# Will this change to a Trainium2 kernel pass its check?

The kernel runs 3 model parts in a row (sdxl, openelm, qwen317) on the 8 cores of one Trainium2 chip. It is written with Tile and Bass and kept as a source tree under src/, which a build step joins into one file. The check builds it, runs it in the instruction-level simulator with the race detector on, and compares the outputs with a reference. The source before the change passes.

## The change

~~~diff
--- a/src/openelm/plan.py
+++ b/src/openelm/plan.py
@@ -13,7 +13,7 @@
     ("e_wo", 53248, [128, 6, 1536], BF16, "s_ag", "e_attn"),
     ("e_wg", 71680, [128, 12, 448], BF16, "s_rs", "e_ffn"),
     ("e_wu", 82432, [128, 12, 448], BF16, "s_rs", "e_ffn"),
-    ("e_wdn", 93184, [128, 4, 1536], BF16, "e_ag", "e_ffn"),
+    ("e_wdn", 93184, [128, 4, 1536], BF16, "e_kv", "e_ffn"),
     ("e_tab", 207360, [96, 4, 5, 32], F32, "s_ffn", "e_in"),
     ("e_mask", 209920, [128, 256], BF16, "s_ffn", "e_attn"),
     ("permE", 210432, [128, 128], BF16, "setup", "q_in"),
--- a/src/qwen317/plan.py
+++ b/src/qwen317/plan.py
@@ -5,9 +5,9 @@
     "q_sum": [("sums", (2, 3), ()), ("spare", (4,), ())],
 }
 REGIONS = [
-    ("q_wg", 0, [128, 16, 768], BF16, "e_kv", "q_ffn"),
+    ("q_wg", 0, [128, 16, 768], BF16, "s_rs", "q_ffn"),
     ("q_wu", 24576, [128, 16, 768], BF16, "e_ag", "q_ffn"),
-    ("q_wdn", 105472, [128, 6, 2048], BF16, "e_rs", "q_ffn"),
+    ("q_wdn", 105472, [128, 6, 2048], BF16, "e_ag", "q_ffn"),
     ("pickQ", 211136, [128, 64], F32, "s_ffn", "q_sum"),
     ("q_hR", 147456, [128, 8, 192], BF16, "q_ag", "q_ffn"),
     ("q_rsR", 156672, [64, 8, 512], BF16, "q_rs", "q_sum"),
--- a/src/schedule.py
+++ b/src/schedule.py
@@ -25,7 +25,7 @@
         setup.load(k)
         attn.run(k)
         attn.exchange(k)
-        stream.go("wco1", "gate", "up", sent=["opS0", "opS1", "ckvS"])
+        stream.go("wco1", "gate", "up", sent=["opS0", "opS1a", "opS1b", "ckvS"])
         rows.run(k)
         ffn.gather(k)
         setup.burst(k, "small_tables", k.pool, tables.small_loads(k))
@@ -33,16 +33,15 @@
         ffn.run(k)
         ffn.exchange(k)
         hand_over.finish(k)
-        stream.go("e_up", sent=["rsS0", "rsS1", "rsS2", "rsS3a", "rsS3b"])
+        stream.go("e_up", "q_gate0", sent=["rsS0", "rsS1", "rsS2", "rsS3a", "rsS3b"])
         with e_qkv.exchange(k):
             hand_over.run(k)
-        stream.go("q_gate0", "q_gate1", sent=["e_kvS"])
+        stream.go("q_gate1", "e_down", sent=["e_kvS"])
         e_attn.run(k)
         e_ffn.gather(k)
-        stream.go("e_down", "q_up0", "q_up1", sent=["e_hS"])
+        stream.go("q_up0", "q_up1", "q_down0", sent=["e_hS"])
         with e_ffn.exchange(k):
             e_ffn.run(k)
-        stream.go("q_down0", sent=["e_rsS0", "e_rsS1a", "e_rsS1b"])
         q_intake.run(k)
         q_ffn.gather(k)
         q_intake.own_out(k)
--- a/src/sdxl/attn.py
+++ b/src/sdxl/attn.py
@@ -6,6 +6,8 @@
 from src.common.warm import warm
 from src.sdxl import cross_kv
 from src.sdxl.config import SLOTS
+CHUNKS = ((("opS0", 0, 0, 512), ("opS0", 512, 512, 512), ("opS0", 1024, 1024, 256)),
+          (("opS1a", 0, 0, 512), ("opS1a", 512, 512, 128), ("opS1b", 0, 640, 512), ("opS1b", 512, 1152, 128)))
 class Heads:
     def __init__(self, s):
         self.s = s
@@ -56,6 +58,8 @@
         heads = range(2 * i, 2 * i + m // 64)
         for hd in heads:
             s.pe.wait(*self.put[hd])
+        if i:
+            s.pe.wait(s.act, self.mixes[i - 1])
         mp = t.bank("attn", "mixed", i)[:, 0:256]
         for kt in range(4):
             v = (t["vo"], t["vr"])[kt // 2][:, kt % 2, :]
@@ -65,19 +69,18 @@
         self.mixed = s.pe.did(inst)
         order = lambda ap, axes: ap.rearrange(f"p ({axes}) -> p r m t", r=8, m=2)
         self.mixes[i] = s.act.take(s.pe, self.mixed, order(t["mixS"][0:m, i, :], "m r t"), order(mp[0:m, :], "r m t"))
-    def project(self, m, slots):
-        s, t, used = self.s, self.s.k.t, {}
-        for n, ps in enumerate(t.banks("attn", f"out{m}")):
-            a, width = 512 * n, min(512, 1280 - 512 * n)
+    def project(self, m, slots, only=range(4)):
+        s, t = self.s, self.s.k.t
+        for n, (ps, (name, at, a, width)) in enumerate(zip(t.banks("attn", f"out{m}"), CHUNKS[m])):
+            if n not in only:
+                continue
             for i in slots:
                 s.pe.wait(s.act, self.mixes[i])
                 rows = SLOTS[i]
                 inst = s.pe.eng.matmul(ps[:, 0:width], t["mixS"][0:rows, i, 128 * m:128 * m + 128], t["s_wo"][0:rows, i, a:a + width], start=i == 0, stop=i == 2)
             if slots[-1] == 2:
                 lane = (s.dve, s.act)[(n + m) % 2]
-                used[lane.name] = lane, lane.take(s.pe, s.pe.did(inst), t[f"opS{m}"][:, a:a + width], ps[:, 0:width])
-        for lane, n in used.values():
-            s.ready(lane, n, t[f"opS{m}"])
+                s.ready(lane, lane.take(s.pe, s.pe.did(inst), t[name][:, at:at + width], ps[:, 0:width]), t[name])
 def run(k):
     with section(k, "attn") as s:
         for lane in (s.act, s.dve):
@@ -92,19 +95,21 @@
             heads.scores(u)
             if u < 4:
                 warm(s, 1 + u % 2, "attn")
-            source.go((0, 0, 0, 0, 3, 3, 2, 3, 3, 2)[u])
+            source.go((0, 0, 0, 3, 3, 3, 2, 3, 2, 0)[u])
+            if u > 7:
+                heads.project(0, (0,), (u - 8,))
             heads.normalize(u - 1)
             heads.turn(u - 2)
             if u == 6:
                 heads.mix(0)
         heads.normalize(9)
         put = source.take()
-        warm(s, 3, "attn")
+        warm(s, 3, "attn", "idle")
         heads.turn(8)
         heads.mix(1)
         heads.turn(9)
         s.pe.wait(s.act, max(put, heads.exp[9]))
-        heads.project(0, (0,))
+        heads.project(0, (0,), (2,))
         heads.mix(2)
         heads.project(0, (1,))
         heads.project(0, (2,))
@@ -116,5 +121,5 @@
         s.finished(s.dve, "P", "PT", "st2", *k.pair)
 def exchange(k):
     t = k.t
-    send_groups(k, [(sums_to_owners(t["opR"], [(m, 0, t[f"opS{m}"]) for m in range(2)], 2), [t["opR"][:]]), cross_kv.sends(k)])
+    send_groups(k, [(sums_to_owners(t["opR"], [(0, 0, t["opS0"]), (1, 0, t["opS1a"]), (1, 640, t["opS1b"])], 2), [t["opR"][:]]), cross_kv.sends(k)])
 
--- a/src/sdxl/ffn.py
+++ b/src/sdxl/ffn.py
@@ -37,7 +37,7 @@
     t = k.t
     with section(k, "sdxl_ffn") as s:
         s.act.eng.preload_act_table(Act.Gelu_apprx_tanh)
-        warm(s, 18, "ffn")
+        warm(s, 22, "ffn")
         clear(s, t["y0R"])
         make_orders(s)
         tables.make(s)
--- a/src/sdxl/plan.py
+++ b/src/sdxl/plan.py
@@ -2,8 +2,8 @@
 BANKS = {
     "ln1": [("turned", (0, 1, 2), ()), ("vectors", (7,), ()), ("spare", (6,), ())],
     "qkv": [("spare", (6,), ()), ("k", (4, 5), ()), ("v", (7, 0), ()), ("q", (1, 2), ()), ("last", (3,), ()), ("mem", (4, 5), ("k",))],
-    "attn": [("scores", (0, 1), ()), ("turned", (2, 3), ()), ("mixed", (4, 5, 4), ()), ("spare", (7,), ()), ("product", (6,), ()),
-             ("out0", (0, 1, 7), ("scores", "spare")), ("out1", (3, 5, 6), ("turned", "mixed", "product")), ("idle", (2,), ("turned",))],
+    "attn": [("scores", (0, 1), ()), ("turned", (2, 3), ()), ("mixed", (4, 4, 4), ()), ("spare", (7,), ()), ("product", (6,), ()),
+             ("out0", (5, 7, 6), ("product", "spare")), ("out1", (0, 1, 3, 2), ("scores", "turned")), ("idle", (4,), ("mixed",))],
     "rows": [("sums", (0, 1), ()), ("spread", (2, 3, 4, 5), ()), ("vectors", (7,), ()), ("small", (2,), ("spread",)),
              ("turned", (3, 2), ("spread", "small")), ("spare", (6,), ())],
     "cross": [("keys_turned", (7, 6), ()), ("queries", (4, 5, 7), ("keys_turned",)), ("scores", (0, 1, 2), ()),
@@ -17,7 +17,8 @@
     ("s_wv", 12800, [128, 10, 320], BF16, "setup", "s_self"),
     ("s_wckv", 19200, [128, 2, 16, 160], BF16, "setup", "s_self"),
     ("s_wo", 29440, [128, 3, 1280], BF16, "setup", "s_self"),
-    *((f"opS{m}", 47360 + 2560 * m, [128, 1280], BF16, "s_self", "s_mix") for m in range(2)),
+    ("opS0", 47360, [128, 1280], BF16, "s_self", "s_mix"),
+    *((f"opS1{c}", 49920 + 1280 * i, [128, 640], BF16, "s_self", "s_mix") for i, c in enumerate("ab")),
     ("s_wcq", 60160, [128, 10, 1280], BF16, "setup", "s_cq"),
     ("s_wco", 85760, [128, 10, 1280], BF16, "setup", "s_rows"),
     ("s_wg", 0, [128, 10, 640], BF16, "s_mix", "s_ffn"),
~~~

## Review

The diff rewrites the projection and the chunk sends of the attention section in src/sdxl/attn.py, and its bank plan in src/sdxl/plan.py. This look asks which waits guard each bank that the scores, turn, mix and project steps write on the tensor engine before the change.

~~~text
$ cat -n src/sdxl/attn.py | sed -n '1,80p'
1	from src.common.arena import BF16
2	from src.common.consts import make_pairs
3	from src.common.exchange import send_groups, sums_to_owners
4	from src.common.order import section
5	from src.common.softmax import divide, exponentials, minus_max
6	from src.common.warm import warm
7	from src.sdxl import cross_kv
8	from src.sdxl.config import SLOTS
9	class Heads:
10	    def __init__(self, s):
11	        self.s = s
12	        self.exp, self.norm, self.turned, self.put, self.mixes = {}, {}, {}, {}, {}
13	    def cols(self, u):
14	        st = self.s.k.t["st2"]
15	        return st[:, 3 * u:3 * u + 1], st[:, 3 * u + 1:3 * u + 2], st[:, 3 * u + 2:3 * u + 3]
16	    def scores(self, u):
17	        s, t = self.s, self.s.k.t
18	        hd, j = u // 2, u % 2
19	        i, rows, cols = hd // 2, slice(64 * (hd % 2), 64 * (hd % 2) + 64), slice(128 * j, 128 * j + 128)
20	        q, *keys = (t[x][:] for x in ("qT2", "kTo2", "kTr2")) if hd == 4 else (t[x][rows, i, :] for x in ("qT", "kTo", "kTr"))
21	        ps, (nmax, tot, _) = t.bank("attn", "scores", u % 2), self.cols(u)
22	        if u > 1:
23	            s.pe.wait(s.act, self.exp[u - 2])
24	        for half in range(2):
25	            inst = s.pe.eng.matmul(ps[:, 256 * half:256 * half + 256], q[:, cols], keys[half], start=True, stop=True)
26	        n = minus_max(s, s.pe.did(inst), ps, nmax)
27	        if u >= 4:
28	            s.act.wait(s.pe, self.turned[u - 4])
29	        self.exp[u] = exponentials(s, n, [ps], [t["P"][:, u % 4, :]], nmax, tot)
30	    def normalize(self, u):
31	        _, tot, inv = self.cols(u)
32	        self.norm[u] = divide(self.s, self.exp[u], [self.s.k.t["P"][:, u % 4, :]], tot, inv)
33	    def turn(self, u):
34	        s, t, hd, j = self.s, self.s.k.t, u // 2, u % 2
35	        pt = t.bank("attn", "turned", hd % 2).bitcast(BF16).rearrange("p (k n) -> p k n", k=4)
36	        s.pe.wait(s.dve, self.norm[u])
37	        if hd >= 2:
38	            s.pe.wait(*self.put[hd - 2])
39	        for kt in range(4):
40	            inst = s.pe.eng.transpose(pt[:, kt, 128 * j:128 * j + 128], t["P"][:, u % 4, 128 * kt:128 * kt + 128], t["ident"][:, :])
41	        self.turned[u] = s.pe.did(inst)
42	        if hd == 4:
43	            lane, cols = (s.act, s.dve)[j], slice(128 * j, 128 * j + 128)
44	            n = lane.take(s.pe, self.turned[u], t["PT"][:, 2, :, cols], pt[:, :, cols])
45	            if j:
46	                self.put[hd] = lane, n
47	            else:
48	                s.pe.wait(lane, n)
49	        elif j:
50	            lane = s.dve if hd % 2 else s.act
51	            if hd >= 2:
52	                lane.wait(s.pe, self.mixed)
53	            self.put[hd] = lane, lane.take(s.pe, self.turned[u], t["PT"][:, hd % 2], pt)
54	    def mix(self, i):
55	        s, t, m = self.s, self.s.k.t, SLOTS[i]
56	        heads = range(2 * i, 2 * i + m // 64)
57	        for hd in heads:
58	            s.pe.wait(*self.put[hd])
59	        mp = t.bank("attn", "mixed", i)[:, 0:256]
60	        for kt in range(4):
61	            v = (t["vo"], t["vr"])[kt // 2][:, kt % 2, :]
62	            for hd in heads:
63	                p = 64 * (hd % 2)
64	                inst = s.pe.eng.matmul(mp[p:p + 64, :], v[:, 64 * hd:64 * hd + 64], t["PT"][:, (0, 1, 0, 1, 2)[hd], kt, :], start=kt == 0, stop=kt == 3)
65	        self.mixed = s.pe.did(inst)
66	        order = lambda ap, axes: ap.rearrange(f"p ({axes}) -> p r m t", r=8, m=2)
67	        self.mixes[i] = s.act.take(s.pe, self.mixed, order(t["mixS"][0:m, i, :], "m r t"), order(mp[0:m, :], "r m t"))
68	    def project(self, m, slots):
69	        s, t, used = self.s, self.s.k.t, {}
70	        for n, ps in enumerate(t.banks("attn", f"out{m}")):
71	            a, width = 512 * n, min(512, 1280 - 512 * n)
72	            for i in slots:
73	                s.pe.wait(s.act, self.mixes[i])
74	                rows = SLOTS[i]
75	                inst = s.pe.eng.matmul(ps[:, 0:width], t["mixS"][0:rows, i, 128 * m:128 * m + 128], t["s_wo"][0:rows, i, a:a + width], start=i == 0, stop=i == 2)
76	            if slots[-1] == 2:
77	                lane = (s.dve, s.act)[(n + m) % 2]
78	                used[lane.name] = lane, lane.take(s.pe, s.pe.did(inst), t[f"opS{m}"][:, a:a + width], ps[:, 0:width])
79	        for lane, n in used.values():
80	            s.ready(lane, n, t[f"opS{m}"])
~~~

The printed lines show scores waiting on exp[u-2], turn on put[hd-2] and mix on put[hd], with mix(0) taken by act. The file continues with run and exchange, as the diff shows. Which waits stand ahead of each project call?

~~~text
$ cat -n src/sdxl/attn.py | sed -n '81,125p'
81	def run(k):
82	    with section(k, "attn") as s:
83	        for lane in (s.act, s.dve):
84	            s.early(lane, reads=(k.pair[0],), writes=("st2", "P"))
85	        make_pairs(s)
86	        heads, source = Heads(s), cross_kv.Products(s)
87	        heads.scores(0)
88	        heads.scores(1)
89	        warm(s, 8, "attn")
90	        heads.normalize(0)
91	        for u in range(2, 10):
92	            heads.scores(u)
93	            if u < 4:
94	                warm(s, 1 + u % 2, "attn")
95	            source.go((0, 0, 0, 0, 3, 3, 2, 3, 3, 2)[u])
96	            heads.normalize(u - 1)
97	            heads.turn(u - 2)
98	            if u == 6:
99	                heads.mix(0)
100	        heads.normalize(9)
101	        put = source.take()
102	        warm(s, 3, "attn")
103	        heads.turn(8)
104	        heads.mix(1)
105	        heads.turn(9)
106	        s.pe.wait(s.act, max(put, heads.exp[9]))
107	        heads.project(0, (0,))
108	        heads.mix(2)
109	        heads.project(0, (1,))
110	        heads.project(0, (2,))
111	        heads.project(1, (0, 1, 2))
112	        warm(s, 4, "attn", "idle")
113	        s.finished(s.pe, "qT", "kTo", "kTr", "qT2", "kTo2", "kTr2", "vo", "vr", "P", "PT", "ident", "mixS", "s_wo", "memT", "s_wckv")
114	        s.seal(s.act, s.dve)
115	        s.finished(s.act, "P", "PT", "mixS", "st2", "epsc", *k.pair)
116	        s.finished(s.dve, "P", "PT", "st2", *k.pair)
117	def exchange(k):
118	    t = k.t
119	    send_groups(k, [(sums_to_owners(t["opR"], [(m, 0, t[f"opS{m}"]) for m in range(2)], 2), [t["opR"][:]]), cross_kv.sends(k)])
~~~

The earlier looks showed calls of s.ready, s.finished and lane.take; the diff now calls s.ready once per chunk, twice for dve on opS0. Does ready in src/common/order.py, imported at line 4, keep the later count or clash?

~~~text
$ cat -n src/common/order.py | sed -n '1,80p'
1	from contextlib import contextmanager
2	from concourse import mybir
3	class Lane:
4	    def __init__(self, name, eng, sem):
5	        self.name, self.eng, self.sem = name, eng, sem
6	        self.start()
7	    def start(self):
8	        self.n, self.seen = 0, {}
9	    def did(self, inst):
10	        inst.then_inc(self.sem, 1)
11	        self.n += 1
12	        return self.n
13	    def wait(self, lane, n=None):
14	        n = lane.n if n is None else n
15	        if self.seen.get(lane.name, 0) < n:
16	            self.eng.wait_ge(lane.sem, n)
17	            self.seen[lane.name] = n
18	    def copy(self, out, src, scale=None):
19	        if self.name == "act":
20	            return self.did(self.eng.copy(out, src) if scale is None else self.eng.activation(out, src, mybir.ActivationFunctionType.Copy, scale=scale))
21	        if scale is None:
22	            return self.did(self.eng.tensor_copy(out, src))
23	        return self.did(self.eng.tensor_scalar(out=out, in0=src, scalar1=scale, scalar2=None, op0=mybir.AluOpType.mult))
24	    def take(self, pe, n, out, src, scale=None):
25	        self.wait(pe, n)
26	        return self.copy(out, src, scale)
27	class Section:
28	    def __init__(self, k, done):
29	        self.k, self.done, self.last, self.sealed = k, done, [], []
30	        self.pe, self.act, self.dve, self.pool = (k.lanes[n] for n in ("pe", "act", "dve", "pool"))
31	        for lane in k.lanes.values():
32	            lane.start()
33	    def ready(self, lane, n, *tensors):
34	        self.done.setdefault((lane.sem, n), []).extend(t[:] for t in tensors)
35	    def finished(self, lane, *tensors):
36	        self.last.append((lane, [self.k.t[t] if isinstance(t, str) else t for t in tensors]))
37	    def early(self, lane, reads=(), writes=()):
38	        for nop, tensors in ((lane.eng.keepalive_nop, reads), (lane.eng.clobber_nop, writes)):
39	            if tensors:
40	                nop([lane.eng.lower_ap((self.k.t[t] if isinstance(t, str) else t)[:]) for t in tensors])
41	    def seal(self, *lanes):
42	        self.sealed += lanes
43	    def close(self):
44	        for lane in self.sealed:
45	            mark = self.k.t["seal_" + lane.name]
46	            lane.did(lane.eng.copy(mark[:], self.k.t["epsc"][0:1, 0:1]) if lane.name == "act" else lane.eng.memset(mark[:], 0.0))
47	            self.finished(lane, mark)
48	        for lane, tensors in self.last:
49	            self.ready(lane, lane.n, *tensors)
50	@contextmanager
51	def section(k, name):
52	    done = {}
53	    with k.tc.tile_critical(name=name, done=done):
54	        s = Section(k, done)
55	        yield s
56	        s.close()
~~~

The diff changes the arguments of source.go, where source is the Products of src/sdxl/cross_kv.py, imported at line 7 of attn.py. What does each source.go group write, in which bank, and what does source.take return and wait for?

~~~text
$ cat -n src/sdxl/cross_kv.py | sed -n '1,80p'
1	from src.common.arena import BF16
2	from src.sdxl.config import CKV, KT_MEM
3	RUN = 4
4	def turn(s, half):
5	    t, n = s.k.t, KT_MEM // 2
6	    ps = t.bank("qkv", "mem", half).bitcast(BF16).rearrange("p (k n) -> p k n", k=n)
7	    for i in range(n):
8	        g, j = divmod(n * half + i, RUN)
9	        first = 128 * RUN * g + j
10	        inst = s.pe.eng.transpose(ps[:, i, :], t["mem"][:, first:128 * RUN * (g + 1):RUN], t["ident"][:, :])
11	    s.act.take(s.pe, s.pe.did(inst), t["memT"][:, n * half:n * half + n, :], ps)
12	class Products:
13	    def __init__(self, s):
14	        self.s, self.i = s, 0
15	        self.ps = s.k.t.bank("attn", "product")[:, 0:2 * CKV]
16	    def go(self, n):
17	        s, t = self.s, self.s.k.t
18	        for kk in range(self.i, min(self.i + n, KT_MEM)):
19	            inst = s.pe.eng.matmul(self.ps.rearrange("p (a n) -> p a n", a=2), t["memT"][:, kk, :], t["s_wckv"][:, :, kk, :], start=kk == 0, stop=kk == KT_MEM - 1)
20	            if kk == KT_MEM - 1:
21	                self.made = s.pe.did(inst)
22	        self.i += n
23	    def take(self):
24	        n = self.s.act.take(self.s.pe, self.made, self.s.k.t["ckvS"][:, :], self.ps)
25	        self.s.ready(self.s.act, n, self.s.k.t["ckvS"])
26	        return n
27	def sends(k):
28	    t = k.t
29	    return [(t[dst][:], t["ckvS"][:, CKV * i:CKV * i + CKV], "repeat", "R p f -> S p R f", {}) for i, dst in enumerate(("ckR", "cvR"))], [t["ckR"][:], t["cvR"][:]]
~~~

Products spread 16 source slices, and the changed tuple entries for u from 2 to 9 sum 0+3+3+3+2+3+2+0=16; ready appends a tensor under each (semaphore, count). The diff splits opS1, renames sent tiles and moves q_wg, q_wdn and e_wdn. Who uses these names and stream.go?

~~~text
$ grep -rnE 'opS|q_wg|q_wdn|e_wdn|REGIONS|BANKS|"(q_gate|q_up|q_down|e_up|e_down)|class |def go|sent' src
src/sdxl/cross_kv.py:12:class Products:
src/sdxl/cross_kv.py:16:    def go(self, n):
src/sdxl/cross.py:18:class Groups:
src/sdxl/attn.py:9:class Heads:
src/sdxl/attn.py:78:                used[lane.name] = lane, lane.take(s.pe, s.pe.did(inst), t[f"opS{m}"][:, a:a + width], ps[:, 0:width])
src/sdxl/attn.py:80:            s.ready(lane, n, t[f"opS{m}"])
src/sdxl/attn.py:119:    send_groups(k, [(sums_to_owners(t["opR"], [(m, 0, t[f"opS{m}"]) for m in range(2)], 2), [t["opR"][:]]), cross_kv.sends(k)])
src/sdxl/plan.py:2:BANKS = {
src/sdxl/plan.py:14:REGIONS = [
src/sdxl/plan.py:20:    *((f"opS{m}", 47360 + 2560 * m, [128, 1280], BF16, "s_self", "s_mix") for m in range(2)),
src/qwen317/plan.py:2:BANKS = {
src/qwen317/plan.py:7:REGIONS = [
src/qwen317/plan.py:8:    ("q_wg", 0, [128, 16, 768], BF16, "e_kv", "q_ffn"),
src/qwen317/plan.py:10:    ("q_wdn", 105472, [128, 6, 2048], BF16, "e_rs", "q_ffn"),
src/qwen317/ffn.py:29:            for ps, w in zip(banks[2 * a:2 * a + 2], ("q_wg", "q_wu")):
src/qwen317/ffn.py:48:    part = lambda n, steps, **ends: accumulate(s, banks[n], lambda i: t["q_hid"][:, i, :], lambda i: t["q_wdn"][:, i, 512 * n:512 * n + 512],
src/qwen317/ffn.py:64:        s.early(s.pe, reads=("q_wg", "q_wu"), writes=(k.pair[0], k.pair[1]))
src/qwen317/ffn.py:70:        s.finished(s.pe, t["q_hT"], t["q_wg"], t["q_wu"], t["q_hn"], t["q_hid"], t["q_wdn"], t["ident"])
src/qwen317/loads.py:11:        out[f"q_down{a}"] = [(t["q_wdn"], t["q_wdn"][:, 3 * a:3 * a + 3, :], w[a])]
src/schedule.py:10:    for table in (consts.REGIONS, s_plan.REGIONS, e_plan.REGIONS, q_plan.REGIONS):
src/schedule.py:12:    for table in (s_plan.BANKS, e_plan.BANKS, q_plan.BANKS):
src/schedule.py:28:        stream.go("wco1", "gate", "up", sent=["opS0", "opS1", "ckvS"])
src/schedule.py:32:        stream.go("down", "e_qkv", "e_wo", sent=["h3S"])
src/schedule.py:36:        stream.go("e_up", sent=["rsS0", "rsS1", "rsS2", "rsS3a", "rsS3b"])
src/schedule.py:39:        stream.go("q_gate0", "q_gate1", sent=["e_kvS"])
src/schedule.py:42:        stream.go("e_down", "q_up0", "q_up1", sent=["e_hS"])
src/schedule.py:45:        stream.go("q_down0", sent=["e_rsS0", "e_rsS1a", "e_rsS1b"])
src/schedule.py:50:        stream.go("q_down1", sent=["q_hS"])
src/common/arena.py:5:class Arena:
src/common/banks.py:1:class Banks:
src/common/stream.py:6:class Stream:
src/common/stream.py:22:    def go(self, *steps, sent=()):
src/common/stream.py:25:            for name in sent:
src/common/stream.py:28:            done[last].extend(k.t[name][:] for name in sent)
src/common/order.py:3:class Lane:
src/common/order.py:27:class Section:
src/common/consts.py:13:REGIONS = [
src/common/kernel.py:7:class Kernel:
src/openelm/plan.py:2:BANKS = {
src/openelm/plan.py:10:REGIONS = [
(47 lines in all)
~~~

The diff changes phase bounds of regions and bank predecessors, and attn.py imports its dtype from src/common/arena.py. How does the arena place regions and free them, and what does bank do with the listed predecessors?

~~~text
$ cat -n src/common/arena.py | sed -n '1,80p'
1	from concourse import mybir
2	F32, BF16 = mybir.dt.float32, mybir.dt.bfloat16
3	SLAB = 212480
4	SIZE = {F32: 4, BF16: 2}
5	class Arena:
6	    def __init__(self, nc, steps):
7	        self.nc, self.steps, self.regions, self.at, self.uses = nc, steps, [], {}, {}
8	        slab = nc.alloc_sbuf_tensor("arena", [128, SLAB // 4], F32)
9	        self.base = nc.lookup_mloc(slab).addr
10	        self.pair = [nc.alloc_psum_tensor(f"pair{i}", [128, 2, 512], F32) for i in range(4)]
11	    def plan_banks(self, table):
12	        for stage, uses in table.items():
13	            holder = {}
14	            for use, banks, leaving in uses:
15	                for q in banks:
16	                    assert holder.get(q, use) in (use, *leaving), f"{stage}: {use} takes bank {q} of {holder[q]}"
17	                    holder[q] = use
18	            self.uses[stage] = {use: banks for use, banks, _ in uses}
19	    def banks(self, stage, use):
20	        return [self.pair[q // 2][:, q % 2, :] for q in self.uses[stage][use]]
21	    def bank(self, stage, use, i=0):
22	        return self.banks(stage, use)[i]
23	    def pair_of(self, stage, use, i=0):
24	        a, b = self.uses[stage][use][2 * i:2 * i + 2]
25	        assert a % 2 == 0 and b == a + 1
26	        return self.pair[a // 2]
27	    def place(self, name, offset, shape, dtype, first, last):
28	        size = SIZE[dtype]
29	        for n in shape[1:]:
30	            size *= n
31	        a, b = self.steps.index(first), self.steps.index(last)
32	        assert a <= b and name not in self.at, f"{name}: {first} comes after {last}, or a name used twice"
33	        assert offset % 32 == 0 and offset + size <= SLAB, f"{name}: [{offset}, {offset + size}) does not fit"
34	        for other, lo, hi, c, d in self.regions:
35	            clash = offset < hi and lo < offset + size and a <= d and c <= b
36	            assert not clash, f"{name} and {other} share bytes while both are live"
37	        self.regions.append((name, offset, offset + size, a, b))
38	        self.at[name] = self.nc.alloc_sbuf_tensor_at(name, list(shape), dtype, offset=self.base + offset)
39	    def place_all(self, table):
40	        for row in table:
41	            self.place(*row)
42	    def __getitem__(self, name):
43	        return self.at[name]
~~~

The arena asserts a bank's holder is the same use or a listed predecessor, and asserts against shared bytes of regions live in overlapping steps. This look at src/schedule.py, named in the diff, asks in which order the steps, sections and stream.go calls stand.

~~~text
$ cat -n src/schedule.py | sed -n '1,60p'
1	from src.common import consts, setup
2	from src.common.order import section
3	from src.common.stream import Stream
4	from src.openelm import attn as e_attn, ffn as e_ffn, hand_over, loads as e_loads, plan as e_plan, qkv as e_qkv, tables
5	from src.qwen317 import ffn as q_ffn, intake as q_intake, loads as q_loads, plan as q_plan
6	from src.sdxl import attn, ffn, loads as s_loads, plan as s_plan, qkv, rows
7	STEPS = ["setup", "s_self", "s_ckv", "s_mix", "s_oproj", "s_cq", "s_rows", "s_ag", "s_ffn", "s_rs", "e_in", "e_kv", "e_attn", "e_ag", "e_ffn", "e_rs",
8	         "q_in", "q_ag", "q_ffn", "q_rs", "q_sum", "end"]
9	def plan(k):
10	    for table in (consts.REGIONS, s_plan.REGIONS, e_plan.REGIONS, q_plan.REGIONS):
11	        k.t.place_all(table)
12	    for table in (s_plan.BANKS, e_plan.BANKS, q_plan.BANKS):
13	        k.t.plan_banks(table)
14	    return Stream(k, s_loads.loads(k) | e_loads.loads(k) | q_loads.loads(k))
15	def run(k):
16	    stream = plan(k)
17	    with k.tc.manual_schedule():
18	        stream.go("x", "qkv")
19	        stream.go("ckv", "wo", "wcq0", "wcq1", "wco0")
20	        setup.load_first(k)
21	        with section(k, "constants") as s:
22	            consts.make(s)
23	        qkv.run(k)
24	        qkv.exchange(k)
25	        setup.load(k)
26	        attn.run(k)
27	        attn.exchange(k)
28	        stream.go("wco1", "gate", "up", sent=["opS0", "opS1", "ckvS"])
29	        rows.run(k)
30	        ffn.gather(k)
31	        setup.burst(k, "small_tables", k.pool, tables.small_loads(k))
32	        stream.go("down", "e_qkv", "e_wo", sent=["h3S"])
33	        ffn.run(k)
34	        ffn.exchange(k)
35	        hand_over.finish(k)
36	        stream.go("e_up", sent=["rsS0", "rsS1", "rsS2", "rsS3a", "rsS3b"])
37	        with e_qkv.exchange(k):
38	            hand_over.run(k)
39	        stream.go("q_gate0", "q_gate1", sent=["e_kvS"])
40	        e_attn.run(k)
41	        e_ffn.gather(k)
42	        stream.go("e_down", "q_up0", "q_up1", sent=["e_hS"])
43	        with e_ffn.exchange(k):
44	            e_ffn.run(k)
45	        stream.go("q_down0", sent=["e_rsS0", "e_rsS1a", "e_rsS1b"])
46	        q_intake.run(k)
47	        q_ffn.gather(k)
48	        q_intake.own_out(k)
49	        q_intake.send_out(k)
50	        stream.go("q_down1", sent=["q_hS"])
51	        hand_over.store_out(k)
52	        q_intake.store_out(k)
53	        q_ffn.run(k)
54	        q_ffn.exchange(k)
55	        q_ffn.finish(k)
~~~

The grep placed Stream at src/common/stream.py line 6 and its go at line 22, where the sent tensors join the done table. What do the weight loads wait for before they overwrite bytes?

~~~text
$ cat -n src/common/stream.py | sed -n '1,50p'
1	RING = 6
2	def tiles(w, p=128):
3	    return w.rearrange("(k p) n -> p k n", p=p)
4	def runs(w, groups, tiles):
5	    return w.rearrange("(g p j) n -> p g j n", g=groups, j=tiles)
6	class Stream:
7	    def __init__(self, k, loads):
8	        self.k, self.loads, self.i = k, loads, 0
9	        self.sems = [k.tc.alloc_semaphore(f"stream{i}") for i in range(RING)]
10	    def issue(self, done, steps):
11	        sp, counts = self.k.sp, [0] * RING
12	        for step in steps:
13	            for tensor, part, source in self.loads[step]:
14	                r = self.i % RING
15	                if counts[r]:
16	                    sp.wait_ge(self.sems[r], counts[r])
17	                sp.dma_start(out=part, in_=source).then_inc(self.sems[r], 16)
18	                counts[r] += 16
19	                done.setdefault((self.sems[r], counts[r]), []).append(tensor[:])
20	                self.i += 1
21	        return self.sems[r], counts[r]
22	    def go(self, *steps, sent=()):
23	        k, done = self.k, {}
24	        with k.tc.tile_critical(name="stream_" + steps[0], done=done):
25	            for name in sent:
26	                k.sp.clobber_nop([k.sp.lower_ap(k.t[name][:])])
27	            last = self.issue(done, steps)
28	            done[last].extend(k.t[name][:] for name in sent)
~~~

The same arena assert needs every region's offset, shape and step range. This grep over src asks which region rows stand beside q_wg at 0, q_wdn at 105472 and e_wdn at 93184, and when each of them begins and ends.

~~~text
$ grep -rnE '^    \*?\(+f?"[A-Za-z_0-9{}]+", [0-9]+.*(BF16|F32)' src
src/sdxl/plan.py:15:    ("s_wq", 0, [128, 10, 320], BF16, "setup", "s_self"),
src/sdxl/plan.py:16:    ("s_wk", 6400, [128, 10, 320], BF16, "setup", "s_self"),
src/sdxl/plan.py:17:    ("s_wv", 12800, [128, 10, 320], BF16, "setup", "s_self"),
src/sdxl/plan.py:18:    ("s_wckv", 19200, [128, 2, 16, 160], BF16, "setup", "s_self"),
src/sdxl/plan.py:19:    ("s_wo", 29440, [128, 3, 1280], BF16, "setup", "s_self"),
src/sdxl/plan.py:20:    *((f"opS{m}", 47360 + 2560 * m, [128, 1280], BF16, "s_self", "s_mix") for m in range(2)),
src/sdxl/plan.py:21:    ("s_wcq", 60160, [128, 10, 1280], BF16, "setup", "s_cq"),
src/sdxl/plan.py:22:    ("s_wco", 85760, [128, 10, 1280], BF16, "setup", "s_rows"),
src/sdxl/plan.py:23:    ("s_wg", 0, [128, 10, 640], BF16, "s_mix", "s_ffn"),
src/sdxl/plan.py:24:    ("s_wu", 12800, [128, 10, 640], BF16, "s_mix", "s_ffn"),
src/sdxl/plan.py:25:    ("s_wdn", 111360, [128, 5, 1280], BF16, "s_mix", "s_ffn"),
src/sdxl/plan.py:26:    ("permS", 130304, [128, 128], BF16, "setup", "e_in"),
src/sdxl/plan.py:27:    ("stl", 132352, [128, 20], F32, "s_rows", "s_rows"),
src/sdxl/plan.py:28:    ("resid", 133376, [128, 640], F32, "s_oproj", "end"),
src/sdxl/plan.py:29:    ("rows6", 166912, [2, 6, 640], BF16, "setup", "s_rows"),
src/sdxl/plan.py:30:    ("row_down", 135936, [2, 640], BF16, "setup", "e_in"),
src/sdxl/plan.py:31:    ("norm4", 161792, [128, 4, 640], BF16, "s_rows", "s_rows"),
src/sdxl/plan.py:32:    ("xg", 199680, [128, 640], F32, "s_rows", "s_rows"),
src/sdxl/plan.py:33:    ("opR", 37120, [64, 8, 640], BF16, "s_self", "s_oproj"),
src/sdxl/plan.py:34:    ("ckR", 141312, [128, 8, 160], BF16, "s_self", "s_rows"),
src/sdxl/plan.py:35:    ("cvR", 143872, [128, 8, 160], BF16, "s_self", "s_rows"),
src/sdxl/plan.py:36:    ("h3Ra", 146432, [128, 8, 320], BF16, "s_ag", "s_ffn"),
src/sdxl/plan.py:37:    ("h3Rb", 151552, [128, 8, 320], BF16, "s_ag", "s_ffn"),
src/sdxl/plan.py:38:    ("rsR", 156672, [128, 8, 640], BF16, "s_rs", "e_in"),
src/sdxl/plan.py:39:    ("y0R", 166912, [128, 8, 640], BF16, "s_ffn", "end"),
src/sdxl/plan.py:40:    *((f"x{j}", 156672 + 2560 * j, [128, 1280], BF16, "setup", "s_self") for j in range(2)),
src/sdxl/plan.py:41:    *((f"xn{j}", 161792 + 2560 * j, [128, 1280], BF16, "s_self", "s_self") for j in range(2)),
src/sdxl/plan.py:42:    ("st1", 132608, [128, 64], F32, "s_self", "s_self"),
src/sdxl/plan.py:43:    ("st2", 132864, [128, 30], F32, "s_self", "s_self"),
src/sdxl/plan.py:44:    ("hT", 177152, [128, 10, 256], BF16, "s_self", "s_self"),
src/sdxl/plan.py:47:    ("vo", 192000, [128, 2, 320], BF16, "s_self", "s_self"),
src/sdxl/plan.py:48:    ("vr", 193280, [128, 2, 320], BF16, "s_self", "s_self"),
src/sdxl/plan.py:49:    ("P", 194560, [128, 4, 512], BF16, "s_self", "s_self"),
src/sdxl/plan.py:50:    ("PT", 198656, [128, 3, 4, 256], BF16, "s_self", "s_self"),
src/sdxl/plan.py:51:    ("mixS", 52480, [128, 3, 256], BF16, "s_self", "s_self"),
src/sdxl/plan.py:52:    ("xr", 204800, [128, 640], BF16, "setup", "s_oproj"),
src/sdxl/plan.py:53:    ("mem", 111360, [128, 2048], BF16, "setup", "s_self"),
src/sdxl/plan.py:54:    ("memT", 115456, [128, 16, 128], BF16, "s_self", "s_self"),
src/sdxl/plan.py:55:    ("ckvS", 146432, [128, 320], BF16, "s_self", "s_mix"),
src/sdxl/plan.py:56:    ("ckT", 179712, [128, 10, 128], BF16, "s_rows", "s_rows"),
(118 lines in all)
~~~

stream.go clobbers each sent tile on sp, issues loads, and ties the sent tiles to the last load. STEPS puts s_rs before e_in, e_kv, e_attn and e_ag. The grep stopped before the openelm rows, so which of them hold bytes below 24576, or from 93184 to 130048?

~~~text
$ cat -n src/openelm/plan.py | sed -n '1,60p'
1	from src.common.arena import F32, BF16
2	BANKS = {
3	    "e_intake": [("picked", (0,), ()), ("small", (1,), ()), ("turned", (2,), ()), ("spare", (7,), ())],
4	    "e_qkv": [("products", (4, 5), ()), ("kv_turned", (3,), ()), ("q_turned", (6,), ())],
5	    "e_attn": [("scores", (0, 1, 2), ()), ("turned", (3, 4, 5), ()), ("values", (6,), ()), ("spare", (7,), ()), ("mixed", (6,), ("values",)),
6	               ("sums", (0,), ("scores",)), ("small", (1,), ("scores",)), ("rows_turned", (2,), ("scores",))],
7	    "e_ffn": [("spare", (7,), ()), ("ring", tuple(range(8)), ("spare",))],
8	    "e_sum": [("sums", (0,), ()), ("spare", (4,), ())],
9	}
10	REGIONS = [
11	    ("e_wq", 25600, [128, 12, 768], BF16, "s_ag", "e_in"),
12	    ("e_wkv", 44032, [128, 2, 12, 192], BF16, "s_ag", "e_in"),
13	    ("e_wo", 53248, [128, 6, 1536], BF16, "s_ag", "e_attn"),
14	    ("e_wg", 71680, [128, 12, 448], BF16, "s_rs", "e_ffn"),
15	    ("e_wu", 82432, [128, 12, 448], BF16, "s_rs", "e_ffn"),
16	    ("e_wdn", 93184, [128, 4, 1536], BF16, "e_ag", "e_ffn"),
17	    ("e_tab", 207360, [96, 4, 5, 32], F32, "s_ffn", "e_in"),
18	    ("e_mask", 209920, [128, 256], BF16, "s_ffn", "e_attn"),
19	    ("permE", 210432, [128, 128], BF16, "setup", "q_in"),
20	    ("e_cs", 210688, [96, 2, 32], BF16, "s_ag", "s_ffn"),
21	    ("e_g", 210816, [96, 2, 64], BF16, "s_ag", "s_ffn"),
22	    ("e_iq", 211072, [128, 1], F32, "s_ag", "s_ffn"),
23	    ("e_ik", 206080, [128, 256], BF16, "s_ffn", "s_ffn"),
24	    ("kvR", 139776, [128, 8, 3, 32], BF16, "e_kv", "e_attn"),
25	    ("e_hRa", 150528, [128, 8, 192], BF16, "e_ag", "e_ffn"),
26	    ("e_hRb", 153600, [128, 8, 192], BF16, "e_ag", "e_ffn"),
27	    ("e_rsR", 156672, [128, 8, 384], BF16, "e_rs", "q_in"),
28	    ("y1R", 61440, [128, 8, 384], BF16, "e_ffn", "end"),
29	    ("ste", 132352, [128, 32], F32, "e_in", "q_in"),
30	    ("e_xn", 177152, [128, 384], BF16, "e_in", "e_attn"),
31	    ("e_hT", 178176, [128, 12, 32], BF16, "e_in", "e_in"),
32	    ("e_q5", 179200, [96, 5, 64], F32, "e_in", "e_in"),
33	    ("e_tmp", 180480, [96, 4, 5, 32], F32, "e_in", "e_in"),
34	    ("e_rot", 183040, [96, 6, 64], BF16, "e_in", "e_in"),
35	    ("e_kvS", 183808, [128, 96], BF16, "e_in", "e_kv"),
36	    ("e_qT", 184064, [64, 3, 128], BF16, "e_in", "e_attn"),
37	    ("e_v", 184832, [128, 3, 2, 64], BF16, "e_attn", "e_attn"),
38	    ("e_P", 185600, [128, 3, 256], BF16, "e_attn", "e_attn"),
39	    ("e_sq", 187392, [96, 5, 64], F32, "e_in", "e_in"),
40	    ("e_PT", 187392, [128, 3, 2, 128], BF16, "e_attn", "e_attn"),
41	    ("e_mT", 188928, [128, 6, 32], BF16, "e_attn", "e_attn"),
42	    ("e_hS", 189440, [128, 12, 32], BF16, "e_attn", "e_ag"),
43	    ("e_hid", 190208, [128, 4, 256], BF16, "e_ffn", "e_ffn"),
44	    ("e_sil", 192512, [128, 2, 256], BF16, "e_ffn", "e_ffn"),
45	    ("e_rsS0", 194560, [128, 1536], BF16, "e_ffn", "e_rs"),
46	    *((f"e_rsS1{c}", 197632 + 1536 * i, [128, 768], BF16, "e_ffn", "e_rs") for i, c in enumerate("ab")),
47	    ("y1", 200704, [128, 384], BF16, "q_in", "end"),
48	]
~~~

The diff passes opS1a and opS1b with columns 0 and 640 to sums_to_owners, imported from src/common/exchange.py at line 3 of attn.py. How does it use column, width and m, and do two half tiles land in opR where one whole tile did?

~~~text
$ cat -n src/common/exchange.py | sed -n '1,75p'
1	from contextlib import contextmanager
2	from src.common.peers import arms, route
3	ALL = [list(range(8))]
4	def issue(cc, recv, sends, acquire, block=False):
5	    inc = 0
6	    for dst, src, kind, pattern, sizes in sends:
7	        inc += cc.remote_dma_broadcast_einops(dst, src, remote_sem=recv, sizes=sizes or None, **{kind: pattern})
8	    cc.wait_inc(recv, inc, acquire=acquire, block_collective=block)
9	def send(k, sends, acquire, block=False):
10	    with k.tc.collective(replica_groups=ALL, shared_outs=acquire, sems=1) as cc:
11	        issue(cc, *cc.sems, sends, acquire, block)
12	def send_groups(k, groups):
13	    with k.tc.collective(replica_groups=ALL, shared_outs=[ap for _, acquire in groups for ap in acquire], sems=len(groups)) as cc:
14	        for recv, (sends, acquire) in zip(cc.sems, groups):
15	            issue(cc, recv, sends, acquire)
16	@contextmanager
17	def around(k, sends, acquire):
18	    with k.tc.collective(replica_groups=ALL, shared_outs=acquire, sems=1) as cc:
19	        yield
20	        issue(cc, *cc.sems, sends, acquire)
21	def all_gather(k, pairs, block=False, apart=False):
22	    if apart:
23	        with k.tc.collective(replica_groups=ALL, shared_outs=[dst for dst, _ in pairs], sems=len(pairs)) as cc:
24	            counts = [cc.remote_dma_broadcast_einops(dst, src, remote_sem=recv, repeat="R p f -> S p R f") for recv, (dst, src) in zip(cc.sems, pairs)]
25	            for recv, count, (dst, _) in zip(cc.sems, counts, pairs):
26	                cc.wait_inc(recv, count, acquire=[dst], block_collective=True)
27	        return
28	    send(k, [(dst, src, "repeat", "R p f -> S p R f", {}) for dst, src in pairs], [dst for dst, _ in pairs], block)
29	def sums_to_owners(dst, pieces, parts):
30	    out, f = [], dst.shape[-1]
31	    for m, c, src in pieces:
32	        n, first = src.shape[-1] // f, 16 * (parts * m + c // f)
33	        out.append((dst[first:first + 16 * n].rearrange_multi_partition("(c t) r f -> c t r f", c=n), src[:], "rearrange", "R (S t) (c f) -> S c t R f", dict(c=n)))
34	    return out
35	def scatter_sums(k, dst, pieces, parts):
36	    send(k, sums_to_owners(dst, pieces, parts), [dst[:]])
37	def scatter_around(k, dst, pieces, parts):
38	    return around(k, sums_to_owners(dst, pieces, parts), [dst[:]])
39	def to_sibling(k, name, pairs):
40	    with k.tc.collective(replica_groups=ALL, shared_outs=[dst[:] for dst, _ in pairs], sems=len(pairs), stream=name) as cc:
41	        for rank, arm in arms(k):
42	            keywords, engines = route(arm, rank, rank ^ 1)
43	            for recv, (dst, src) in zip(cc.sems, pairs):
44	                cc.remote_dma(dst[:], src[:], remote_sem=recv, **keywords)
45	            for recv, (dst, _) in zip(cc.sems, pairs):
46	                cc.wait_inc(recv, engines, acquire=[dst[:]])
~~~

The openelm rows hold no bytes below 25600; exchange.py puts opS1a at opR rows from 32 and opS1b from 48, as 16*(2*1+640//640). The earlier grep stopped at src/sdxl/plan.py line 56: do the rows after it, or the bank rows, clash with q_wg from s_rs or the new layout?

~~~text
$ cat -n src/sdxl/plan.py | sed -n '1,75p'
1	from src.common.arena import F32, BF16
2	BANKS = {
3	    "ln1": [("turned", (0, 1, 2), ()), ("vectors", (7,), ()), ("spare", (6,), ())],
4	    "qkv": [("spare", (6,), ()), ("k", (4, 5), ()), ("v", (7, 0), ()), ("q", (1, 2), ()), ("last", (3,), ()), ("mem", (4, 5), ("k",))],
5	    "attn": [("scores", (0, 1), ()), ("turned", (2, 3), ()), ("mixed", (4, 5, 4), ()), ("spare", (7,), ()), ("product", (6,), ()),
6	             ("out0", (0, 1, 7), ("scores", "spare")), ("out1", (3, 5, 6), ("turned", "mixed", "product")), ("idle", (2,), ("turned",))],
7	    "rows": [("sums", (0, 1), ()), ("spread", (2, 3, 4, 5), ()), ("vectors", (7,), ()), ("small", (2,), ("spread",)),
8	             ("turned", (3, 2), ("spread", "small")), ("spare", (6,), ())],
9	    "cross": [("keys_turned", (7, 6), ()), ("queries", (4, 5, 7), ("keys_turned",)), ("scores", (0, 1, 2), ()),
10	              ("turned", (0, 1, 2), ("scores",)), ("spare", (3,), ()), ("mixed", (6, 7, 6), ("keys_turned", "queries")), ("next", (4, 5), ("queries",))],
11	    "ffn": [("spare", (7,), ()), ("ring", tuple(range(8)), ("spare",))],
12	    "sum": [("sums", (6, 7), ()), ("spare", (4,), ())],
13	}
14	REGIONS = [
15	    ("s_wq", 0, [128, 10, 320], BF16, "setup", "s_self"),
16	    ("s_wk", 6400, [128, 10, 320], BF16, "setup", "s_self"),
17	    ("s_wv", 12800, [128, 10, 320], BF16, "setup", "s_self"),
18	    ("s_wckv", 19200, [128, 2, 16, 160], BF16, "setup", "s_self"),
19	    ("s_wo", 29440, [128, 3, 1280], BF16, "setup", "s_self"),
20	    *((f"opS{m}", 47360 + 2560 * m, [128, 1280], BF16, "s_self", "s_mix") for m in range(2)),
21	    ("s_wcq", 60160, [128, 10, 1280], BF16, "setup", "s_cq"),
22	    ("s_wco", 85760, [128, 10, 1280], BF16, "setup", "s_rows"),
23	    ("s_wg", 0, [128, 10, 640], BF16, "s_mix", "s_ffn"),
24	    ("s_wu", 12800, [128, 10, 640], BF16, "s_mix", "s_ffn"),
25	    ("s_wdn", 111360, [128, 5, 1280], BF16, "s_mix", "s_ffn"),
26	    ("permS", 130304, [128, 128], BF16, "setup", "e_in"),
27	    ("stl", 132352, [128, 20], F32, "s_rows", "s_rows"),
28	    ("resid", 133376, [128, 640], F32, "s_oproj", "end"),
29	    ("rows6", 166912, [2, 6, 640], BF16, "setup", "s_rows"),
30	    ("row_down", 135936, [2, 640], BF16, "setup", "e_in"),
31	    ("norm4", 161792, [128, 4, 640], BF16, "s_rows", "s_rows"),
32	    ("xg", 199680, [128, 640], F32, "s_rows", "s_rows"),
33	    ("opR", 37120, [64, 8, 640], BF16, "s_self", "s_oproj"),
34	    ("ckR", 141312, [128, 8, 160], BF16, "s_self", "s_rows"),
35	    ("cvR", 143872, [128, 8, 160], BF16, "s_self", "s_rows"),
36	    ("h3Ra", 146432, [128, 8, 320], BF16, "s_ag", "s_ffn"),
37	    ("h3Rb", 151552, [128, 8, 320], BF16, "s_ag", "s_ffn"),
38	    ("rsR", 156672, [128, 8, 640], BF16, "s_rs", "e_in"),
39	    ("y0R", 166912, [128, 8, 640], BF16, "s_ffn", "end"),
40	    *((f"x{j}", 156672 + 2560 * j, [128, 1280], BF16, "setup", "s_self") for j in range(2)),
41	    *((f"xn{j}", 161792 + 2560 * j, [128, 1280], BF16, "s_self", "s_self") for j in range(2)),
42	    ("st1", 132608, [128, 64], F32, "s_self", "s_self"),
43	    ("st2", 132864, [128, 30], F32, "s_self", "s_self"),
44	    ("hT", 177152, [128, 10, 256], BF16, "s_self", "s_self"),
45	    *((name, a, [128, 2, 256], BF16, "s_self", "s_self") for name, a in (("qT", 187392), ("kTo", 188928), ("kTr", 190464))),
46	    *((name, a, [64, 256], BF16, "s_self", "s_self") for name, a in (("qT2", 188416), ("kTo2", 189952), ("kTr2", 191488))),
47	    ("vo", 192000, [128, 2, 320], BF16, "s_self", "s_self"),
48	    ("vr", 193280, [128, 2, 320], BF16, "s_self", "s_self"),
49	    ("P", 194560, [128, 4, 512], BF16, "s_self", "s_self"),
50	    ("PT", 198656, [128, 3, 4, 256], BF16, "s_self", "s_self"),
51	    ("mixS", 52480, [128, 3, 256], BF16, "s_self", "s_self"),
52	    ("xr", 204800, [128, 640], BF16, "setup", "s_oproj"),
53	    ("mem", 111360, [128, 2048], BF16, "setup", "s_self"),
54	    ("memT", 115456, [128, 16, 128], BF16, "s_self", "s_self"),
55	    ("ckvS", 146432, [128, 320], BF16, "s_self", "s_mix"),
56	    ("ckT", 179712, [128, 10, 128], BF16, "s_rows", "s_rows"),
57	    ("c_xn", 182272, [128, 640], BF16, "s_rows", "s_rows"),
58	    ("h2T", 183552, [128, 10, 64], BF16, "s_rows", "s_rows"),
59	    ("cqT", 186112, [128, 10, 64], BF16, "s_rows", "s_rows"),
60	    ("cmT", 187392, [128, 10, 64], BF16, "s_rows", "s_rows"),
61	    ("cP", 194560, [128, 10, 128], BF16, "s_rows", "s_rows"),
62	    ("cPT", 197120, [128, 10, 128], BF16, "s_rows", "s_rows"),
63	    ("stc", 132864, [128, 32], F32, "s_rows", "s_rows"),
64	    ("f_xn", 177152, [128, 640], BF16, "s_rows", "s_rows"),
65	    ("h3S", 178432, [128, 10, 64], BF16, "s_rows", "s_ag"),
66	    ("hid", 187392, [128, 5, 512], BF16, "s_ffn", "s_ffn"),
67	    ("gel", 192512, [128, 2, 512], BF16, "s_ffn", "s_ffn"),
68	    *((f"rsS{m}", 194560 + 2560 * m, [128, 1280], BF16, "s_ffn", "s_rs") for m in range(3)),
69	    *((f"rsS3{c}", 202240 + 1280 * i, [128, 640], BF16, "s_ffn", "s_rs") for i, c in enumerate("ab")),
70	    ("y0", 204800, [128, 640], BF16, "e_in", "end"),
71	]
~~~

src/sdxl/plan.py shows no row below 24576 living past s_ffn, so q_wg from s_rs clashes with no sdxl or openelm row. The sdxl rows at 85760 and 111360 end by s_ffn. Not opened: qwen317 neighbours, warm, and how Tile reads several done counts of one tile. Does the changed kernel pass its check?

## Verdict

1. The change moves attention banks, starts out0 early, splits opS1 and loads weights earlier.
2. Mixed banks were 4, 5, 4. Now each mix uses bank 4. The added wait on mixes[i-1] orders the matmul after the act copy. The idle warm before mix(1) follows the mixes[0] wait of project at u=8.
3. out0 takes banks 5, 7, 6. Bank 6 is written after the wait on max(put, exp[9]), where put is the count of the product copy. Bank 5 held qkv results; likely ordered by later act and dve waits and the section boundary.
4. out1 takes 0, 1, 3, 2: exp[9] covers the scores, put[3] in mix(1) covers bank 3, put[4] in mix(2) and the wait in turn(8) cover bank 2.
5. Product slices still sum to 16 (0+3+3+3+2+3+2+0), so made exists at take.
6. opS1a and opS1b go to opR rows 32 and 48, 16 rows each, as columns 0 and 640 did.
7. q_wg ends at 24576, below e_wq at 25600, and s_wg and s_wu end at s_ffn. e_wdn and q_wdn meet at 105472; s_wco and s_wdn end before them.
8. Open: two dve counts for opS0 in done, the unread qwen317 rows, and the lost e_rsS clobber before q_down0. Old stream code registers one tile under several counts, which makes a fault unlikely but closes nothing.
9. The bank 4 reuse weighs most and comes out ordered.

Forecast: passes.

## The check

~~~text
tile_stack_sdxl_openelm_qwen317.py: 41 modules, 1685 lines
Relative error of output 0 in the simulator: 4.892e-03
Relative error of output 1 in the simulator: 6.228e-03
Relative error of output 2 in the simulator: 7.330e-03
1 passed
~~~

## What the pass rests on

The check passed, with relative errors up to 7.330e-03 on output 2, which agrees with the verdict. Bank 4 now serves all three mixes. Is the added wait on mixes[i-1] in src/sdxl/attn.py what orders mix(2) after the act copy of mix(1), or does another wait cover it?

The wait on mixes[i-1] holds the mix matmuls until act has copied the previous mix out of bank 4. For mix(1) the wait on mixes[0] at u=8 covers it already. For mix(2) nothing read does: the act waits before it, among them the one in turn(8) and the one on max(put, exp[9]), reach counts taken before the mixes[1] copy, and put[4] is the count of a dve copy that waits for turned[9], with no wait behind it that reaches the mixes[1] copy. Without the wait, the matmul of mix(2) writes partitions 0 to 63 of bank 4 unordered with the act read of mix(1).

~~~diff
--- a/src/sdxl/attn.py
+++ b/src/sdxl/attn.py
@@ -58,8 +58,6 @@
         heads = range(2 * i, 2 * i + m // 64)
         for hd in heads:
             s.pe.wait(*self.put[hd])
-        if i:
-            s.pe.wait(s.act, self.mixes[i - 1])
         mp = t.bank("attn", "mixed", i)[:, 0:256]
         for kt in range(4):
             v = (t["vo"], t["vr"])[kt // 2][:, kt % 2, :]
~~~

The build should accept the kernel, and the simulator should stop the run over PSUM bank 4, between the tensor engine's matmul of mix(2) and the act copy of mix(1).

~~~text
tile_stack_sdxl_openelm_qwen317.py: 41 modules, 1683 lines
E   concourse.bass_interp.WorkerRaceCondition: Worker process crashed during simulation: 1 (exit code 1), 2 (exit code 1), 3 (exit code 1), 4 (exit code 1), 5 (exit code 1), 6 (exit code 1), 7 (exit code 1), 8 (exit code 1)
E   Worker 1 raised bass_rust.PsumBankConflict: PSUM bank conflict (core 0): PE WRITE(pair2) and the earlier Activation READ(pair2) both use PSUM bank 4, partitions 0-31, and nothing orders them: the earlier instruction is Activation instruction #33 and engine PE is only synchronized with Activation instructions through #32. Two engines may not access one 2048-byte PSUM bank within the same 32-partition quadrant at the same time, reads included and whether or not their bytes overlap (here partitions 0-127 on Activation and 0-63 on PE): the bank is one single-ported RAM per partition and the hardware does not arbitrate. On trn2 the NEFF runs to completion and NRT reports TRAINIUM_NC_ERROR_TYPE_PSUM_COLLISION (NRT_EXEC_COMPLETED_WITH_ERR, code 1004), a colliding read can return corrupted data and a colliding Activation or DVE write is mostly dropped; measured for every pairing of a PE write, an Activation read or write and a DVE read or write in one block, clean across quadrants and across banks. Order the two with a semaphore wait, or put them on different banks. (neuron-cc's schedule
E   Prior Instruction I-2319 : ACT TensorCopy wait:S[lane_pe]>=38 out=[dt.bfloat16@timed_kernel/mixS_152_set+256:[[768, 128], [16, 8], [128, 2], [1, 16]]] in=[dt.float32@pair2_set:[[1024, 128], [1, 256]]]  update:S[lane_act]++1 layer=timed_kernel
E   Current Instruction I-2329 :  PE Matmult wait:S[lane_dve]>=61 out=[dt.float32@pair2_set:[[1024, 64], [1, 256]]] in=[dt.bfloat16@timed_kernel/PT_151_set+2048:[[3072, 128], [1, 256]], dt.bfloat16@timed_kernel/vo_148_set+256:[[640, 128], [1, 64]]] start_tensor_calc=True stop_tensor_calc=False tile_size=(128, 64) tile_position=(0, 0)  layer=timed_kernel
E   Prior READ AP: PhysicalAccessPattern(ap=[[1024, 128], [1, 256]], offset=0, dtype=dt.float32, dynamic_ap_info=None, memref='pair2', memsetref='pair2_set', shape_register=None, bass_ap=None)
E   Current WRITE AP: PhysicalAccessPattern(ap=[[1024, 64], [1, 256]], offset=0, dtype=dt.float32, dynamic_ap_info=None, memref='pair2', memsetref='pair2_set', shape_register=None, bass_ap=None)
E   Prior Instruction Traceback:
E     File "test_sim_stack_sdxl_openelm_qwen317.py", line 1161, in test_tile_stack_sdxl_openelm_qwen317
E       _rtest()
E     File "test_sim_stack_sdxl_openelm_qwen317.py", line 867, in test_tile_stack_sdxl_openelm_qwen317
E       _ret = tile_stack_sdxl_openelm_qwen317_kernel(tc, ins, outs)
E     File "src/main.py:13, in tile_stack_sdxl_openelm_qwen317_kernel
E       schedule__run(common_kernel__Kernel(tc, ins, outs, schedule__STEPS))
E     File "src/schedule.py:26, in schedule__run
E       sdxl_attn__run(k)
E     File "src/sdxl/attn.py:107, in sdxl_attn__run
E       heads.mix(1)
E     File "src/sdxl/attn.py:69, in mix
E       self.mixes[i] = s.act.take(s.pe, self.mixed, order(t["mixS"][0:m, i, :], "m r t"), order(mp[0:m, :], "r m t"))
E     File "src/common/order.py:26, in take
E       return self.copy(out, src, scale)
E     File "src/common/order.py:20, in copy
E       return self.did(self.eng.copy(out, src) if scale is None else self.eng.activation(out, src, common_order__mybir.ActivationFunctionType.Copy, scale=scale))
E   Current Instruction Traceback:
E     File "test_sim_stack_sdxl_openelm_qwen317.py", line 1161, in test_tile_stack_sdxl_openelm_qwen317
E       _rtest()
E     File "test_sim_stack_sdxl_openelm_qwen317.py", line 867, in test_tile_stack_sdxl_openelm_qwen317
E       _ret = tile_stack_sdxl_openelm_qwen317_kernel(tc, ins, outs)
E     File "src/main.py:13, in tile_stack_sdxl_openelm_qwen317_kernel
E       schedule__run(common_kernel__Kernel(tc, ins, outs, schedule__STEPS))
E     File "src/schedule.py:26, in schedule__run
E       sdxl_attn__run(k)
E     File "src/sdxl/attn.py:111, in sdxl_attn__run
E       heads.mix(2)
E     File "src/sdxl/attn.py:66, in mix
E       inst = s.pe.eng.matmul(mp[p:p + 64, :], v[:, 64 * hd:64 * hd + 64], t["PT"][:, (0, 1, 0, 1, 2)[hd], kt, :], start=kt == 0, stop=kt == 3)
E   (The other workers' errors are in this exception's `raised`, and on stderr.)
1 failed
~~~

## Why

In src/sdxl/attn.py, mix(0), mix(1) and mix(2) of the changed kernel all write PSUM bank 4, and the PE wait on mixes[i-1] puts the matmuls of mix(2) after act's copy of mix(1) into mixS. With that wait removed, Worker 1 raised PsumBankConflict between these two accesses: PE was synchronized with Activation through #32, while the copy was #33. The runs do not isolate the bank moves of out0 and out1, the opS1 split or the earlier weight loads.

In both versions that passed, a PE wait reached act's copy of the previous mix in bank 4 before the next mix wrote that bank, and the version whose PE synchronization stopped one act instruction short of that copy failed.

Read before the verdict: src/sdxl/attn.py:1-80, src/sdxl/attn.py:81-125, src/common/order.py:1-80, src/sdxl/cross_kv.py:1-80, src/common/arena.py:1-80, src/schedule.py:1-60, src/common/stream.py:1-50, src/openelm/plan.py:1-60, src/common/exchange.py:1-75, src/sdxl/plan.py:1-75.
